# Will this change to a Trainium2 kernel pass its check?

The kernel runs 4 model parts in a row (deberta, vae, musicgen, opt350) on the 8 cores of one Trainium2 chip. It is written with Tile and Bass and kept as a source tree under src/, which a build step joins into one file. The check builds it, runs it in the instruction-level simulator with the race detector on, and compares the outputs with a reference. The source before the change passes.

## The change

~~~diff
--- a/src/common/exchange.py
+++ b/src/common/exchange.py
@@ -1,3 +1,4 @@
+from src.common.routes import arms
 CHIP = [list(range(8))]
 def _send(tc, out, in_, **pattern):
     with tc.collective(replica_groups=CHIP, shared_outs=[out], sems=1) as cc:
@@ -6,8 +7,35 @@
         cc.wait_inc(arrived, inc, acquire=[out])
 def gather(env, out, in_):
     _send(env.tc, out, in_, repeat="R p f -> S p R f")
-def gather_rows(env, out, in_):
-    _send(env.tc, out, in_, repeat="R p f -> S (R p) f")
 def scatter(env, out, in_):
     _send(env.tc, out, in_, rearrange="R p (S f) -> S p R f")
+def collect(env, landing, in_, out, rows):
+    tc, nc = env.tc, env.nc
+    with tc.collective(replica_groups=CHIP, shared_outs=[landing], sems=1, stream="collect") as cc:
+        (arrived,) = cc.sems
+        for arm in arms(tc):
+            if arm.rank:
+                at = landing[rows * (arm.rank - 1) : rows * arm.rank, :]
+                cc.remote_dma(at, in_, remote_sem=arrived, **arm.to(0))
+            else:
+                cc.wait_entry_barrier(synchronizes=[landing])
+                nc.gpsimd.dma_start(out=out[0:rows, :], in_=in_)
+                cc.wait_inc(arrived, sum(arm.increments(src, 0) for src in range(1, 8)), acquire=[landing])
+                nc.gpsimd.dma_start(out=out[rows : 8 * rows, :], in_=landing)
+def spread(env, out, in_, rows):
+    tc, nc = env.tc, env.nc
+    senders = out.shape[0] // rows
+    with tc.collective(replica_groups=CHIP, shared_outs=[out], sems=1) as cc:
+        (arrived,) = cc.sems
+        for arm in arms(tc):
+            me = arm.rank
+            if me < senders:
+                at = out[rows * me : rows * (me + 1), :]
+                for dst in range(8):
+                    if dst != me:
+                        cc.remote_dma(at, in_, remote_sem=arrived, **arm.to(dst))
+                nc.gpsimd.dma_start(out=at, in_=in_)
+            else:
+                cc.wait_entry_barrier(synchronizes=[out])
+            cc.wait_inc(arrived, sum(arm.increments(src, me) for src in range(senders) if src != me), acquire=[out])
 
--- /dev/null
+++ b/src/common/routes.py
@@ -0,0 +1,17 @@
+from concourse.mybir import EngineType
+from concourse.replica_groups import get_cc_xor_peer_info
+POOL = [EngineType.Pool]
+class Arm:
+    def __init__(self, arm):
+        self.rank, self._base, self._node = arm.logical % 8, arm.logical - arm.logical % 8, arm.node_id_4
+    def _peer(self, src, dst):
+        return get_cc_xor_peer_info(self._base + src, src ^ dst, node_id_4=self._node)
+    def to(self, dst):
+        p = self._peer(self.rank, dst)
+        return dict(pid=p.peer_pid, routing_id=p.peer_routing_id, dma_engine_mask=p.peer_dma_mask)
+    def increments(self, src, dst):
+        return self._peer(src, dst).peer_dma_mask.bit_count()
+def arms(tc):
+    for arm in tc.SwitchCoreId(POOL):
+        yield Arm(arm)
+
--- a/src/deberta/layer.py
+++ b/src/deberta/layer.py
@@ -1,5 +1,5 @@
 from src.common.env import BF
-from src.common.exchange import gather_rows, scatter
+from src.common.exchange import collect, scatter
 from src.common.loads import column, repeated
 from src.deberta.attention import Attention, main_batches, rest_batch
 from src.deberta.config import D, MAIN0, OWN_MAIN, OWN_REST, RT, T
@@ -54,9 +54,8 @@
         self.y_rest = self.env.arena("dr_y")
         Rows(self.env, "dr_", OWN_REST, self.w).run(self.mix_rest, self.own_rest, self.y_rest)
     def store(self, rest):
-        env, nc = self.env, self.env.nc
+        env = self.env
         n, y, lo, hi = (OWN_REST, self.y_rest, 0, MAIN0) if rest else (OWN_MAIN, self.y_main, MAIN0, T)
-        rows = nc.dram_tensor(f"y0_{lo}", [8 * n, D], BF)
-        gather_rows(env, rows[:, :], y[:n, :])
-        nc.scalar.dma_start(out=env.outs[0][lo:hi, :], in_=rows[:, :])
+        landing = env.nc.dram_tensor(f"y0_{lo}", [7 * n, D], BF)
+        collect(env, landing[:, :], y[:n, :], env.outs[0][lo:hi, :], n)
 
--- a/src/musicgen/layer.py
+++ b/src/musicgen/layer.py
@@ -1,6 +1,5 @@
-from src.common.consts import SEL_OWN
 from src.common.env import ACT, ALU, BF, F32
-from src.common.exchange import gather, scatter
+from src.common.exchange import gather, scatter, spread
 from src.common.heads import causal_mask, two_heads
 from src.common.norms import row_norm
 from src.common.products import columns_product, rows_product, sum_parts, transposed
@@ -25,17 +24,16 @@
         self.cv = self._copy("cv", rows_product(env, self.w["cv"], memt, KM, T))
     def _pick_rows(self, y1):
         env, nc = self.env, self.env.nc
-        odd, sel = self.buf("odd"), self.buf("sel")
+        odd = self.buf("odd")
         nc.gpsimd.memset(odd[:], 0.0)
         nc.gpsimd.affine_select(out=odd[:], in_=odd[:], pattern=[[-2, 64]], compare_op=ALU.not_equal, fill=1.0, base=-1, channel_multiplier=1)
-        for r in range(2):
-            nc.vector.tensor_scalar_mul(sel[:, r, :], odd[:], env.consts.col(SEL_OWN + r))
         ps = env.banks("m")
-        nc.tensor.matmul(ps[:], lhsT=sel[:].rearrange("p a b -> p (a b)"), rhs=y1[:], start=True, stop=True)
-        mine, got, x = self._copy("mine", ps[:]), self.buf("got"), self.buf("x")
-        gather(env, got[:], mine[:])
-        nc.vector.tensor_add(out=x[:, 0, :], in0=got[:, 0, :], in1=got[:, 1, :])
-        nc.gpsimd.tensor_copy(out=x[:, 1, :], in_=x[:, 0, :])
+        nc.tensor.matmul(ps[:64, :], lhsT=odd[:], rhs=y1[:], start=True, stop=True)
+        mine, got, x = self.buf("mine"), self.buf("got"), self.buf("x")
+        nc.vector.tensor_copy(out=mine[:64, :], in_=ps[:64, :])
+        spread(env, got[:], mine[:64, :], 64)
+        for h in range(2):
+            nc.vector.tensor_copy(out=x[:, h, :], in_=got[:])
         return x[:].rearrange("p a b -> p (a b)")
     def _normed(self, x, norm):
         h = self.buf("h")
--- a/src/musicgen/plan.py
+++ b/src/musicgen/plan.py
@@ -17,10 +17,9 @@
     Buf("m_w_down", (KF, D), BF, "v3", "m3"),
     *(Buf(f"m_{v}_m", (D,), BF, "v3", "m3") for v in "gb"),
     Buf("m_mask", (T,), F32, "m1", "m1"),
-    Buf("m_odd", (64,), F32, "m1", "m1"),
-    Buf("m_sel", (2, 64), BF, "m1", "m1"),
+    Buf("m_odd", (64,), BF, "m1", "m1"),
     Buf("m_mine", (512,), BF, "m1", "m1"),
-    Buf("m_got", (8, 512), BF, "m1", "m1"),
+    Buf("m_got", (512,), BF, "m1", "m1"),
     Buf("m_x", (2, 512), F32, "m1", "m1"),
     Buf("m_x1", (D,), F32, "m1", "m2"),
     Buf("m_x2", (D,), F32, "m2", "m3"),
--- a/src/vae/layer.py
+++ b/src/vae/layer.py
@@ -1,5 +1,5 @@
 from src.common.env import ACT, ALU, BF
-from src.common.exchange import gather, gather_rows
+from src.common.exchange import collect, gather
 from src.common.products import transposed
 from src.vae.attention import attend, project, transposed_product
 from src.vae.config import C, HALO, KC, OWN, T
@@ -60,8 +60,6 @@
         nc.vector.tensor_copy(out=self.out[:], in_=ps[:])
         return self.out
     def store(self):
-        env = self.env
-        rows = env.nc.dram_tensor("y1_rows", [T, C], BF)
-        gather_rows(env, rows[:, :], self.out[:])
-        env.nc.scalar.dma_start(out=env.outs[1], in_=rows[:, :])
+        landing = self.env.nc.dram_tensor("y1_rows", [T - OWN, C], BF)
+        collect(self.env, landing[:, :], self.out[:], self.env.outs[1], OWN)
 
~~~

## Review

The change replaces the row gathers by collect and the musicgen gather by spread, which use remote_dma under SwitchCoreId. How does the musicgen layer build and use odd, sel, mine, got and x, and which collectives follow the row pick?

~~~text
$ cat -n src/musicgen/layer.py | sed -n '1,80p'
1	from src.common.consts import SEL_OWN
2	from src.common.env import ACT, ALU, BF, F32
3	from src.common.exchange import gather, scatter
4	from src.common.heads import causal_mask, two_heads
5	from src.common.norms import row_norm
6	from src.common.products import columns_product, rows_product, sum_parts, transposed
7	from src.musicgen.config import D, DM, EPS, KD, KF, KM, MASKED, OWN_D, SCALE, T
8	from src.musicgen.weights import Weights
9	class Layer:
10	    def __init__(self, env):
11	        self.env, self.weights = env, Weights(env)
12	        self.w, self.buf = self.weights.w, lambda n: env.arena(f"m_{n}")
13	    def _copy(self, name, ps, scale=None):
14	        t, nc = self.buf(name), self.env.nc
15	        if scale is None:
16	            nc.vector.tensor_copy(out=t[:], in_=ps)
17	        else:
18	            nc.vector.tensor_scalar_mul(t[:], ps, scale)
19	        return t
20	    def source(self):
21	        env = self.env
22	        mem = self.weights.source()
23	        memt = transposed(env, self.buf("memT"), mem, DM)
24	        self.ckt = self._copy("ckT", columns_product(env, self.w["ck"], memt, KM, T))
25	        self.cv = self._copy("cv", rows_product(env, self.w["cv"], memt, KM, T))
26	    def _pick_rows(self, y1):
27	        env, nc = self.env, self.env.nc
28	        odd, sel = self.buf("odd"), self.buf("sel")
29	        nc.gpsimd.memset(odd[:], 0.0)
30	        nc.gpsimd.affine_select(out=odd[:], in_=odd[:], pattern=[[-2, 64]], compare_op=ALU.not_equal, fill=1.0, base=-1, channel_multiplier=1)
31	        for r in range(2):
32	            nc.vector.tensor_scalar_mul(sel[:, r, :], odd[:], env.consts.col(SEL_OWN + r))
33	        ps = env.banks("m")
34	        nc.tensor.matmul(ps[:], lhsT=sel[:].rearrange("p a b -> p (a b)"), rhs=y1[:], start=True, stop=True)
35	        mine, got, x = self._copy("mine", ps[:]), self.buf("got"), self.buf("x")
36	        gather(env, got[:], mine[:])
37	        nc.vector.tensor_add(out=x[:, 0, :], in0=got[:, 0, :], in1=got[:, 1, :])
38	        nc.gpsimd.tensor_copy(out=x[:, 1, :], in_=x[:, 0, :])
39	        return x[:].rearrange("p a b -> p (a b)")
40	    def _normed(self, x, norm):
41	        h = self.buf("h")
42	        row_norm(self.env, x, T, D, *self.weights.norms[norm], h[:], EPS, self.buf("t"), self.buf("u"))
43	        return transposed(self.env, self.buf("hT"), h, D)
44	    def _add_output(self, weight, mt, x, name):
45	        env, nc = self.env, self.env.nc
46	        got, y = self.buf("all"), self.buf(name)
47	        gather(env, got[:], mt[:])
48	        for h in range(2):
49	            at = slice(512 * h, 512 * (h + 1))
50	            nc.vector.tensor_add(out=y[:, at], in0=rows_product(env, self.w[weight], got, KD, T, at), in1=x[:, at])
51	        return y[:]
52	    def self_attention(self, y1):
53	        env = self.env
54	        mask = self.buf("mask")
55	        causal_mask(env, mask, MASKED)
56	        x = self._pick_rows(y1)
57	        ht = self._normed(x, "a")
58	        qt = self._copy("qT", columns_product(env, self.w["q"], ht, KD, T), -SCALE)
59	        kt = self._copy("kT", columns_product(env, self.w["k"], ht, KD, T))
60	        v = self._copy("v", rows_product(env, self.w["v"], ht, KD, T))
61	        self.x = self._add_output("o", two_heads(env, self.buf, qt, kt, v, mask), x, "x1")
62	    def cross_attention(self):
63	        env = self.env
64	        ht = self._normed(self.x, "c")
65	        qt = self._copy("qT", columns_product(env, self.w["cq"], ht, KD, T), -SCALE)
66	        self.x = self._add_output("co", two_heads(env, self.buf, qt, self.ckt, self.cv), self.x, "x2")
67	    def mlp(self):
68	        env, nc = self.env, self.env.nc
69	        ht = self._normed(self.x, "m")
70	        ps, hid = env.banks("m"), self.buf("hid")
71	        for f in range(KF):
72	            columns_product(env, self.w["up"], ht, KD, T, slice(128 * f, 128 * (f + 1)), ps[:, T * f : T * (f + 1)])
73	        nc.scalar.activation(out=hid[:].rearrange("p f t -> p (f t)"), in_=ps[:], func=ACT.Gelu_apprx_tanh)
74	        part, parts = self.buf("part"), self.buf("parts")
75	        for h in range(2):
76	            at = slice(512 * h, 512 * (h + 1))
77	            ps = rows_product(env, self.w["down"], hid, KF, T, at)
78	            nc.vector.scalar_tensor_tensor(out=part[:, at], in0=self.x[:, at], scalar=0.125, in1=ps, op0=ALU.mult, op1=ALU.add)
79	        scatter(env, parts[:], part[:])
80	        own, self.y = self._copy("own", sum_parts(env, parts, OWN_D)), self.buf("y")
~~~

Lines 26 to 39 of src/musicgen/layer.py show that rows from ranks 0 and 1 were summed. Which lines of the Tile files define collective, its remote_dma, wait_entry_barrier, wait_inc and SwitchCoreId?

~~~text
$ grep -rnE '^ *(async )?def (collective|SwitchCoreId|switch_core_id|remote_dma[a-z_]*|wait_entry_barrier|wait_inc|get_cc_xor_peer_info|local_increments|_remote[a-z_]*|_open[a-z_]*|_close[a-z_]*|_entry[a-z_]*|_exit[a-z_]*)\b|^class .*(CollectiveContext|OpenSend|SwitchCore)' lib/concourse
(library or docs, not printed)
~~~

The grep pointed to lib/concourse/tile.py: the context class at line 603, remote_dma at 1108, wait_entry_barrier at 1200 and collective at 2266. What state does the context class keep?

~~~text
$ cat -n lib/concourse/tile.py | sed -n '603,682p'
(library or docs, not printed)
~~~

The same grep pointed to lib/concourse/tile.py line 1108. How does remote_dma take its wait on the entry barrier?

~~~text
$ cat -n lib/concourse/tile.py | sed -n '1108,1187p'
(library or docs, not printed)
~~~

The same grep pointed to lib/concourse/tile.py line 2266 for collective. What are the rules for shared_outs, sems and stream?

~~~text
$ cat -n lib/concourse/tile.py | sed -n '2266,2345p'
(library or docs, not printed)
~~~

The lines showed that remote_dma takes its entry wait through _entry_barrier_wait_once. The hazards are entry counts met early (collect, spread) and output only on rank 0. How are barrier semaphores and the ready signal built?

~~~text
$ cat -n lib/concourse/tile.py | sed -n '2346,2425p'
(library or docs, not printed)
~~~

The grep pointed to lib/concourse/tile.py line 1416 for the entry wait that is taken once. Is that wait kept per arm?

~~~text
$ cat -n lib/concourse/tile.py | sed -n '1405,1470p'
(library or docs, not printed)
~~~

The lines of tile.py 2363 to 2367 say that a body whose transfers do not tie all cores of a group to each other needs alternate_barrier_sems; the diff omits it. Does the library test this elsewhere?

~~~text
$ grep -rnE 'alternate_barrier_sems|tie every core|before its own|every other core|ties? (all|the) cores' lib/concourse
(library or docs, not printed)
~~~

The source before the change is the baseline for the exchange: how do the unchanged gathers send, and does each unchanged body have all cores send to all cores?

~~~text
$ cat -n src/common/exchange.py | sed -n '1,12p'
1	CHIP = [list(range(8))]
2	def _send(tc, out, in_, **pattern):
3	    with tc.collective(replica_groups=CHIP, shared_outs=[out], sems=1) as cc:
4	        (arrived,) = cc.sems
5	        inc = cc.remote_dma_broadcast_einops(out, in_, remote_sem=arrived, **pattern)
6	        cc.wait_inc(arrived, inc, acquire=[out])
7	def gather(env, out, in_):
8	    _send(env.tc, out, in_, repeat="R p f -> S p R f")
9	def gather_rows(env, out, in_):
10	    _send(env.tc, out, in_, repeat="R p f -> S (R p) f")
11	def scatter(env, out, in_):
12	    _send(env.tc, out, in_, rearrange="R p (S f) -> S p R f")
~~~

The lines of tile.py 2398 to 2425 gave the barrier semaphores and the slots that the ready signal waits on, but not its emission. What do the signal and the wait on the barrier semaphore look like in lines 2426 to 2500?

~~~text
$ cat -n lib/concourse/tile.py | sed -n '2425,2504p'
(library or docs, not printed)
~~~

The grep for definitions pointed to lib/concourse/replica_groups.py line 551 for get_cc_xor_peer_info. Is the mask the same when sender and receiver compute it?

~~~text
$ cat -n lib/concourse/replica_groups.py | sed -n '545,615p'
(library or docs, not printed)
~~~

The peer lines compute masks for ordered pairs, and the counts use that mask (increments in src/common/routes.py). Nothing tested the missing option in the lines read. Which semaphores do lines 1853 to 1930 of tile.py give to a key without alternation?

~~~text
$ cat -n lib/concourse/tile.py | sed -n '1853,1930p'
(library or docs, not printed)
~~~

Lines 1853 to 1898 of tile.py give a key without alternation and without an entry one barrier set. The remaining question is whether the run reports the barrier count that a later collective's signal can meet.

## Verdict

1. The change replaces full broadcasts by collect (ranks 1 to 7 send to rank 0) and spread (ranks 0 and 1 send to the others). Before, each body was the broadcast at exchange.py line 5, and each core waited for all arrivals.
2. tile.py lines 611 to 615 and 2422 to 2428: apart from some earlier slots on trn2, a ready signal is held back until each slot of its own collective, and of the one before it under the same token, has reached the count that this core announced for it by then, settled ones excepted. Lines 2363 to 2367 require alternate_barrier_sems where transfers do not tie every core to every other. Neither new body passes it; lines 1890 to 1892 then keep one barrier set.
3. Spread: rank 2 hears from ranks 0 and 1, then signals for the gather of musicgen/layer.py line 47. Nothing read orders that signal after rank 4's wait_entry_barrier, so it can count in place of rank 3's late signal. In collect, ranks 1 to 7 receive nothing, so the next collect signal has the same gap unless other exchanges tie the cores.
4. Closed: counts use the ordered mask (replica_groups.py 551 to 565; increments in src/common/routes.py); the entry wait is kept per block (tile.py 1416 to 1429).
5. Open: outputs 0 and 1 are written on rank 0 only, and the comparison was not seen; the detector's rule was not seen in source; the barrier's step count was not read. The barrier count weighs most, and a semaphore race is likely.

Forecast: semaphore race.

## The check

~~~text
tile_stack_deberta_vae_musicgen_opt350.py: 35 modules, 1372 lines
E   concourse.bass_interp.WorkerRaceCondition: Worker process crashed during simulation: 2 (exit code 1), 4 (exit code 1), 6 (exit code 1), 7 (exit code 1), 8 (exit code 1)
E   Worker 2 raised bass_rust.SemaphoreRace: Pool (I-1875) waits for semaphore $254 monotonic_254 >= 16, which can be met by core 1 (I-1864) (incremented it to 2), core 0 (I-1864) (incremented it to 4), core 5 (I-1864) (incremented it to 6), core 3 (I-1864) (incremented it to 8), core 7 (I-1864) (incremented it to 10), core 2 (I-1864) (incremented it to 12), core 6 (I-1864) (incremented it to 14), core 4 (I-1864) (incremented it to 16) and also by core 0 (I-1864) (incremented it to 4), core 5 (I-1864) (incremented it to 6), core 3 (I-1864) (incremented it to 8), core 7 (I-1864) (incremented it to 10), core 2 (I-1864) (incremented it to 12), core 6 (I-1864) (incremented it to 14), core 4 (I-1864) (incremented it to 16), core 4 (I-2692) (incremented it to 18): on hardware the wait may pass after either.
E   (The other workers' errors are in this exception's `raised`, and on stderr.)
1 failed
~~~

## Finding the cause

The run gave a SemaphoreRace on monotonic_254: worker 2, I-1875, waits for 16 and core 4's I-2692 can also meet it. Which semaphores and instructions do the other workers' reports in check.log name, and do they carry source lines?

~~~text
$ grep -rnE 'SemaphoreRace|monotonic_|exchange.py|I-1864|I-2692|I-1875' check.log
29:bass_rust.SemaphoreRace: Pool (I-1877) waits for semaphore $254 monotonic_254 >= 16, which can be met by core 3 (I-1864) (incremented it to 2), core 0 (I-1864) (incremented it to 4), core 1 (I-1864) (incremented it to 6), core 5 (I-1864) (incremented it to 8), core 7 (I-1864) (incremented it to 10), core 2 (I-1864) 
43:bass_rust.SemaphoreRace: Pool (I-1868) waits for semaphore $254 monotonic_254 >= 16, which can be met by core 7 (I-1864) (incremented it to 2), core 0 (I-1864) (incremented it to 4), core 1 (I-1864) (incremented it to 6), core 5 (I-1864) (incremented it to 8), core 3 (I-1864) (incremented it to 10), core 2 (I-1864) 
57:bass_rust.SemaphoreRace: Pool (I-1875) waits for semaphore $254 monotonic_254 >= 16, which can be met by core 1 (I-1864) (incremented it to 2), core 0 (I-1864) (incremented it to 4), core 5 (I-1864) (incremented it to 6), core 3 (I-1864) (incremented it to 8), core 7 (I-1864) (incremented it to 10), core 2 (I-1864) 
71:bass_rust.SemaphoreRace: Pool (I-1870) waits for semaphore $254 monotonic_254 >= 16, which can be met by core 5 (I-1864) (incremented it to 2), core 0 (I-1864) (incremented it to 4), core 1 (I-1864) (incremented it to 6), core 3 (I-1864) (incremented it to 8), core 7 (I-1864) (incremented it to 10), core 2 (I-1864) 
87:bass_rust.SemaphoreRace: core 4 (I-2692) increments semaphore 254:monotonic_254 from 18 to 20 and is ordered neither after Pool (I-1867)'s wait for it >= 16 nor after core 6 (I-1864) (incremented it to 2), core 0 (I-1864) (incremented it to 4), core 1 (I-1864) (incremented it to 6), core 5 (I-1864) (incremented it t
102:E   Worker 2 raised bass_rust.SemaphoreRace: Pool (I-1875) waits for semaphore $254 monotonic_254 >= 16, which can be met by core 1 (I-1864) (incremented it to 2), core 0 (I-1864) (incremented it to 4), core 5 (I-1864) (incremented it to 6), core 3 (I-1864) (incremented it to 8), core 7 (I-1864) (incremented it to
~~~

The changed exchange file sets the options of both new bodies: which collective lines stand there?

~~~text
$ cat -n src/common/exchange.py | sed -n '1,41p'
1	from src.common.routes import arms
2	CHIP = [list(range(8))]
3	def _send(tc, out, in_, **pattern):
4	    with tc.collective(replica_groups=CHIP, shared_outs=[out], sems=1) as cc:
5	        (arrived,) = cc.sems
6	        inc = cc.remote_dma_broadcast_einops(out, in_, remote_sem=arrived, **pattern)
7	        cc.wait_inc(arrived, inc, acquire=[out])
8	def gather(env, out, in_):
9	    _send(env.tc, out, in_, repeat="R p f -> S p R f")
10	def scatter(env, out, in_):
11	    _send(env.tc, out, in_, rearrange="R p (S f) -> S p R f")
12	def collect(env, landing, in_, out, rows):
13	    tc, nc = env.tc, env.nc
14	    with tc.collective(replica_groups=CHIP, shared_outs=[landing], sems=1, stream="collect") as cc:
15	        (arrived,) = cc.sems
16	        for arm in arms(tc):
17	            if arm.rank:
18	                at = landing[rows * (arm.rank - 1) : rows * arm.rank, :]
19	                cc.remote_dma(at, in_, remote_sem=arrived, **arm.to(0))
20	            else:
21	                cc.wait_entry_barrier(synchronizes=[landing])
22	                nc.gpsimd.dma_start(out=out[0:rows, :], in_=in_)
23	                cc.wait_inc(arrived, sum(arm.increments(src, 0) for src in range(1, 8)), acquire=[landing])
24	                nc.gpsimd.dma_start(out=out[rows : 8 * rows, :], in_=landing)
25	def spread(env, out, in_, rows):
26	    tc, nc = env.tc, env.nc
27	    senders = out.shape[0] // rows
28	    with tc.collective(replica_groups=CHIP, shared_outs=[out], sems=1) as cc:
29	        (arrived,) = cc.sems
30	        for arm in arms(tc):
31	            me = arm.rank
32	            if me < senders:
33	                at = out[rows * me : rows * (me + 1), :]
34	                for dst in range(8):
35	                    if dst != me:
36	                        cc.remote_dma(at, in_, remote_sem=arrived, **arm.to(dst))
37	                nc.gpsimd.dma_start(out=at, in_=in_)
38	            else:
39	                cc.wait_entry_barrier(synchronizes=[out])
40	            cc.wait_inc(arrived, sum(arm.increments(src, me) for src in range(senders) if src != me), acquire=[out])
~~~

The reports all name semaphore 254 with first count 16. An assertion near tile.py 1998 has a message on a stream used with and without alternation: does that apply to spread on the default stream?

~~~text
$ cat -n lib/concourse/tile.py | sed -n '1960,2030p'
(library or docs, not printed)
~~~

In check.log, what do the reports on semaphore 254 show?

~~~text
$ cat -n check.log | sed -n '60,104p'
71	bass_rust.SemaphoreRace: Pool (I-1870) waits for semaphore $254 monotonic_254 >= 16, which can be met by core 5 (I-1864) (incremented it to 2), core 0 (I-1864) (incremented it to 4), core 1 (I-1864) (incremented it to 6), core 3 (I-1864) (incremented it to 8), core 7 (I-1864) (incremented it to 10), core 2 (I-1864) (incremented it to 12), core 6 (I-1864) (incremented it to 14), core 4 (I-1864) (incremented it to 16) and also by core 0 (I-1864) (incremented it to 4), core 1 (I-1864) (incremented it to 6), core 3 (I-1864) (incremented it to 8), core 7 (I-1864) (incremented it to 10), core 2 (I-1864) (incremented it to 12), core 6 (I-1864) (incremented it to 14), core 4 (I-1864) (incremented it to 16), core 4 (I-2692) (incremented it to 18): on hardware the wait may pass after either.
72	Worker 7 failed:
87	bass_rust.SemaphoreRace: core 4 (I-2692) increments semaphore 254:monotonic_254 from 18 to 20 and is ordered neither after Pool (I-1867)'s wait for it >= 16 nor after core 6 (I-1864) (incremented it to 2), core 0 (I-1864) (incremented it to 4), core 1 (I-1864) (incremented it to 6), core 5 (I-1864) (incremented it to 8), core 3 (I-1864) (incremented it to 10), core 7 (I-1864) (incremented it to 12), core 2 (I-1864) (incremented it to 14), core 4 (I-1864) (incremented it to 16), which that wait counted: on hardware it may land first and be what that wait saw instead.
101	E   concourse.bass_interp.WorkerRaceCondition: Worker process crashed during simulation: 2 (exit code 1), 4 (exit code 1), 6 (exit code 1), 7 (exit code 1), 8 (exit code 1)
102	E   Worker 2 raised bass_rust.SemaphoreRace: Pool (I-1875) waits for semaphore $254 monotonic_254 >= 16, which can be met by core 1 (I-1864) (incremented it to 2), core 0 (I-1864) (incremented it to 4), core 5 (I-1864) (incremented it to 6), core 3 (I-1864) (incremented it to 8), core 7 (I-1864) (incremented it to 10), core 2 (I-1864) (incremented it to 12), core 6 (I-1864) (incremented it to 14), core 4 (I-1864) (incremented it to 16) and also by core 0 (I-1864) (incremented it to 4), core 5 (I-1864) (incremented it to 6), core 3 (I-1864) (incremented it to 8), core 7 (I-1864) (incremented it to 10), core 2 (I-1864) (incremented it to 12), core 6 (I-1864) (incremented it to 14), core 4 (I-1864) (incremented it to 16), core 4 (I-2692) (incremented it to 18): on hardware the wait may pass after either.
103	E   (The other workers' errors are in this exception's `raised`, and on stderr.)
~~~

On trn2, lines 1978 to 2003 of tile.py can refuse mixed use of a named stream only when an entry is asked for; spread is on the default stream, so it is not refused there. check.log lines 71 and 87 show core 4's I-2692 raising semaphore 254 past 16. Does alternation of both new bodies end the race?

The message names semaphore 254: Pool waits for 16, which eight I-1864 signals of 2 reach, while I-2692 of core 4 adds 2 more and is not ordered after the wait. The semaphore starts at 0 there, so it is likely that of the stream opened at exchange.py line 14, with I-1864 and I-2692 the signals of its first two collects. Ranks 1 to 7 send to rank 0 only (lines 17 to 19) and receive nothing, so core 4 can signal the second collect while another core still waits for the first; that signal can replace a late one. tile.py lines 2363 to 2367 ask for alternate_barrier_sems in such bodies. The change omitted it at lines 14 and 28; at line 28, ranks 2 to 7 send nothing, so the later gather's signal has the same gap.

~~~diff
--- a/src/common/exchange.py
+++ b/src/common/exchange.py
@@ -11,7 +11,7 @@
     _send(env.tc, out, in_, rearrange="R p (S f) -> S p R f")
 def collect(env, landing, in_, out, rows):
     tc, nc = env.tc, env.nc
-    with tc.collective(replica_groups=CHIP, shared_outs=[landing], sems=1, stream="collect") as cc:
+    with tc.collective(replica_groups=CHIP, shared_outs=[landing], sems=1, stream="collect", alternate_barrier_sems=True) as cc:
         (arrived,) = cc.sems
         for arm in arms(tc):
             if arm.rank:
@@ -25,7 +25,7 @@
 def spread(env, out, in_, rows):
     tc, nc = env.tc, env.nc
     senders = out.shape[0] // rows
-    with tc.collective(replica_groups=CHIP, shared_outs=[out], sems=1) as cc:
+    with tc.collective(replica_groups=CHIP, shared_outs=[out], sems=1, alternate_barrier_sems=True) as cc:
         (arrived,) = cc.sems
         for arm in arms(tc):
             me = arm.rank
~~~

The semaphore race should go away, because a third collect can signal the first set again after the second set's barrier is passed, and spread gets a set apart from the gathers. The kernel likely passes; the outputs written on rank 0 only stay the main uncertainty.

~~~text
tile_stack_deberta_vae_musicgen_opt350.py: 35 modules, 1372 lines
Relative error of output 0 in the simulator: 5.122e-03
Relative error of output 1 in the simulator: 5.355e-03
Relative error of output 2 in the simulator: 5.813e-03
Relative error of output 3 in the simulator: 1.060e-02
1 passed
~~~

The fix was run again with one part left out at a time (lines of the changed kernel):
- src/common/exchange.py:14: needed; without it: E   concourse.bass_interp.WorkerRaceCondition: Worker process crashed during simulation: 2 (exit code 1), 6 (exit code 1), 7 (exit code 1), 8 (exit code 1)
- src/common/exchange.py:28: needed; without it: E   concourse.bass_interp.WorkerRaceCondition: Worker process crashed during simulation: 3 (exit code 1), 4 (exit code 1), 5 (exit code 1), 6 (exit code 1), 7 (exit code 1), 8 (exit code 1)

## Why

In src/common/exchange.py, collect has ranks 1 to 7 send to rank 0 alone, and spread has only ranks 0 and 1 send, so a core can signal a later barrier while another still waits at the earlier one. The first run's SemaphoreRace on semaphore 254 fits this: core 4's I-2692 is not ordered after a Pool wait for 16 that counted eight I-1864 increments, and may land first. No printed line ties semaphore 254 to either body. With alternate_barrier_sems=True at lines 14 and 28 the kernel passed; leaving out either one brought back WorkerRaceCondition, whose printed text names no semaphore.

In these runs, gather and scatter, where every core broadcasts, held without alternate_barrier_sems in the source before the change and in the version that passed; the kernel with collect and spread failed when either lacked it and held when both had it.

Read before the verdict: src/musicgen/layer.py:1-80, lib/concourse/tile.py:603-682, lib/concourse/tile.py:1108-1187, lib/concourse/tile.py:2266-2345, lib/concourse/tile.py:2346-2425, lib/concourse/tile.py:1405-1470, src/common/exchange.py:1-12, lib/concourse/tile.py:2425-2504, lib/concourse/replica_groups.py:545-615, lib/concourse/tile.py:1853-1930.
